# Will this change to a Trainium2 kernel pass its check?

The kernel runs 3 model parts in a row (aimv2, helium, llama1b) on the 8 cores of one Trainium2 chip. It is written with Tile and Bass and kept as a source tree under src/, which a build step joins into one file. The check builds it, runs it in the instruction-level simulator with the race detector on, and compares the outputs with a reference. The source before the change passes.

## The change

~~~diff
--- a/src/aimv2/plan.py
+++ b/src/aimv2/plan.py
@@ -9,7 +9,9 @@
     "table": ([P, TOKENS], F32),
 }
 TURNED = {"hT": ([P, KT, TOKENS], BF16)}
-SQUARES = per(TILES, "sq", [P, KT, P], BF16)
+SQUARE = ([P, KT, P], BF16)
+SQUARE0 = {"sq0": SQUARE}
+SQUARES = {f"sq{t}": SQUARE for t in range(1, TILES)}
 WEIGHTS = {
     **per(PARTS, "w1", [P, 2, STEP, P], BF16),
     "w1v": ([P, KT, P], BF16),
@@ -61,6 +63,7 @@
         self.at = {}
         self.lay(ENTRY, arena.ENTRY, arena.ENTRY_KEYS)
         self.lay(TURNED, arena.ENTRY_KEYS, arena.ENTRY_END)
+        self.lay(SQUARE0, arena.RECEIVE + (TILES + 1) * KT * P * 2, arena.RECEIVE_END)
         self.lay(SQUARES, arena.ENTRY_KEYS, arena.ENTRY_END)
         self.lay(WEIGHTS, arena.WEIGHTS1, arena.WEIGHTS1_END)
         self.lay(SOFTMAX, arena.SOFTMAX1, arena.HEADS1)
--- a/src/common/arena.py
+++ b/src/common/arena.py
@@ -18,7 +18,7 @@
 assert RECEIVE_END <= SLAB
 AIMV2 = SimpleNamespace(
     rows=(0, 1, 2, 3), q=4, k=5, v=6, table=7,
-    scores=(0, 1, 2, 3), weights=(4, 7), mix=(5, 6), project=(7, 1, 2, 3),
+    scores=(0, 1, 2, 3), weights=(4, 7), mix=(5, 6), project=(3, 1, 2, 3),
     gate=(4, 4, 6, 4), up=(5, 5, 7, 5), hidden=(0, 1), third=(4, 4, 6, 4), down=((6, 7), (2, 3), (2, 3), (2, 3)),
     fold=(2, 6, 2, 2), out=(2, 3, 3, 3),
 )
--- a/src/common/gains.py
+++ b/src/common/gains.py
@@ -1,21 +1,19 @@
 from src.common import arena
-from src.common.arena import wide
 from src.common.types import BF16, P
 RAW = {
     "entry": ("aimv2_g_a", 2, 4),
     "first": ("aimv2_g_m", 8, 1),
     "second": ("helium_g_a", 2, 8),
-    "third": ("llama1b_g_a", 8, 2),
+    "third": ("llama1b_g_a", 1, 16),
 }
 GROUPS = (("entry", "first"), ("second", "third"))
 class Gains:
     def __init__(self, arena_, at, end):
         self.raw = {}
-        self.raw["entry"], early = self.place(arena_, "entry", arena.HIDDEN1, arena.HIDDEN1_END)
-        self.raw["second"], _ = self.place(arena_, "second", early, arena.HIDDEN1_END)
-        for name in ("first", "third"):
-            self.raw[name], at = self.place(arena_, name, at, end)
-        self.end = at
+        self.raw["entry"], self.end = self.place(arena_, "entry", at, end)
+        at = arena.HIDDEN1
+        for name in ("first", "second", "third"):
+            self.raw[name], at = self.place(arena_, name, at, arena.HIDDEN1_END)
     def place(self, arena_, name, at, end):
         _, rows, step = RAW[name]
         return arena_.place(f"gain_{name}", [rows, step * P], BF16, at, end)
@@ -26,17 +24,18 @@
 def turn(k, number, which):
     nc, bank, columns, ident = k.nc, k.bank[number], getattr(k.consts, f"gains{which}"), k.consts.ident
     k.take(k.pe, number)
-    at = 0
+    at, total = 0, columns.shape[1]
     for name in GROUPS[which - 1]:
         _, rows, step = RAW[name]
         raw = k.gains.raw[name]
         steps = raw[:].rearrange("a (p b) -> a b p", b=step)
         for b in range(step):
-            inst = nc.tensor.transpose(wide(bank)[:, at : at + rows], steps[:, b, :], ident[0:rows, 0:rows])
+            one = dict(start=at == 0, stop=at + rows == total)
+            inst = nc.tensor.matmul(bank[:, at : at + rows], steps[:, b, :], ident[0:rows, 0:rows], **one)
             at += rows
     mark = k.pe.add(inst)
     k.pe.over(*(k.gains.raw[name] for name in GROUPS[which - 1]))
     k.dve.wait(mark)
-    k.give(k.dve.add(nc.vector.tensor_copy(columns[:], wide(bank)[:, 0:at])), number, f"gains{which}")
+    k.give(k.dve.add(nc.vector.tensor_copy(columns[:], bank[:, 0:total])), number, f"gains{which}")
     k.dve.over(bank)
 
--- a/src/common/stream.py
+++ b/src/common/stream.py
@@ -4,7 +4,7 @@
         self.tc, self.nc = tc, tc.nc
         self.ring = [tc.alloc_semaphore(f"load{i}") for i in range(RING)]
         self.next = 0
-    def load(self, name, loads, queue="sync", after=()):
+    def load(self, name, loads, queue="sync", after=(), cap=None):
         done, count, engine = {}, {}, getattr(self.nc, queue)
         with self.tc.tile_critical(name=name, done=done):
             if after:
@@ -14,7 +14,7 @@
                 i = self.next % RING
                 self.next += 1
                 count[i] = count.get(i, 0) + 16
-                engine.dma_start(dst, src).then_inc(self.ring[i], 16)
+                engine.dma_start(dst, src, **({"max_dma_last_dim": cap} if cap else {})).then_inc(self.ring[i], 16)
                 done.setdefault((self.ring[i], count[i]), []).append(tensor[:])
 def pieces(tensor, dst, src, step):
     n = dst.shape[1]
--- a/src/helium/loads.py
+++ b/src/helium/loads.py
@@ -12,8 +12,9 @@
     loads = [(raw, raw[:], k.ins[name][:, :].rearrange("(t p) c -> p t c", p=P)) for raw, name in ((b.cosn, "helium_cos"), (b.sinn, "helium_sin"))]
     k.stream.load("load_angles", loads)
 def load_front(k, b, after):
-    low, high = rows(k, b, 0), rows(k, b, 1)
-    k.stream.load("load_helium", [*low, *high], after=after)
+    k.stream.load("load_helium", [*rows(k, b, 0), rows(k, b, 1)[0]], after=after)
+def load_upper(k, b, after):
+    k.stream.load("load_helium_up", rows(k, b, 1)[1:], after=after)
 def load_back(k, b, after):
     src = k.ins["helium_w_o"][:, :].rearrange("(k p) c -> p k c", p=P)
     k.stream.load("load_helium_o", pieces(b.wo, b.wo[:], src, 8), after=after)
--- a/src/helium/project.py
+++ b/src/helium/project.py
@@ -9,7 +9,6 @@
     by_tile = out.rearrange("p (i j) -> p j i", j=KT)
     for j in range(KT):
         inst = k.nc.tensor.matmul(by_tile[:, j, :], a.zR[t][:, j, :], b.own[:, rows], start=j == 0, stop=False)
-    k.pe.over(a.zR[t], b.own)
     return inst
 def parts(b, t, h, cols):
     mix = (b.mixa, b.mixb)[h][t]
@@ -19,7 +18,7 @@
     for j, number in enumerate(HALVES):
         inst = residual(k, a, b, t, k.bank[number][:, 0:P], slice(j * P // KT, (j + 1) * P // KT))
     k.pe.add(inst)
-    k.pe.over(*(k.bank[number] for number in HALVES))
+    k.pe.over(a.zR[t], b.own, *(k.bank[number] for number in HALVES))
 def run_second(k, b, t):
     for j, number in enumerate(HALVES):
         inst = matmul.accumulate(k.nc, k.bank[number][:, 0:P], parts(b, t, 0, slice(j * P, (j + 1) * P)), start=False, stop=False)
@@ -45,7 +44,7 @@
     for h in range(HEADS):
         inst = matmul.accumulate(nc, out, parts(b, t, h, slice(0, OUT)), start=False, stop=h == HEADS - 1)
     n = k.pe.add(inst)
-    k.pe.over(b.mixa[t], b.mixb[t], b.wo)
+    k.pe.over(b.mixa[t], b.mixb[t], b.wo, a.zR[t], b.own)
     k.act.wait(n)
     b.at["projected", t] = k.give(k.act.add(nc.scalar.copy(b.ys[t][:], out)), number)
     k.act.over(k.bank[number], b.ys[t])
--- a/src/helium/qkv.py
+++ b/src/helium/qkv.py
@@ -10,8 +10,8 @@
     received, z = z_tile(a, t)
     if part < 2:
         k.take(k.pe, RAW[t][part])
+    k.pe.wait(*(b.at.get(("added", min(part, 1), j)) for j in range(KT)))
     if part == 0:
-        k.pe.wait(*(b.at.get(("added", j)) for j in range(KT)))
         for h in range(HEADS):
             cols = slice(h * P, (h + 1) * P)
             inst = matmul.accumulate(nc, k.bank[first][:, cols], [(column(b.wqkv, j, h * P, P), z[:, j, :]) for j in range(KT)])
--- a/src/helium/weights.py
+++ b/src/helium/weights.py
@@ -1,31 +1,32 @@
 from src.common.types import ACT, ALU, P
-from src.helium.config import GAIN, HEADS, PAIR, TILES
+from src.helium.config import GAIN, HEADS, KT, PAIR, TILES
 Q = HEADS * P
 def column(w, j, c, n):
     m, u = divmod(j, PAIR)
     first, width = (0, Q) if c < Q else (c - c % P, P)
     at = PAIR * first + u * width + c - first
     return w[:, m, at : at + n]
-def scale(k, b, lane, half, tiles):
+def scale(k, b, lane, half, part, tiles):
     tensor = (b.wqkv, b.wtwin)[half]
     k.take(lane, "gains2")
     for i in tiles:
         m, u = divmod(i, PAIR)
         gain = GAIN + 2 * i + half
         g = k.consts.gains2[:, gain : gain + 1]
-        for w in (column(tensor, i, 0, Q), tensor[:, m, PAIR * Q :].rearrange("p (s u c) -> p s u c", s=2, u=PAIR)[:, :, u, :]):
-            if lane is k.act:
-                n = lane.add(k.nc.scalar.activation(w, w, ACT.Copy, scale=g))
-            else:
-                n = lane.add(k.nc.vector.tensor_scalar(w, w, g, None, ALU.mult))
-        b.at["scaled", half, i] = n
+        w = tensor[:, m, PAIR * Q :].rearrange("p (s u c) -> p s u c", s=2, u=PAIR)[:, :, u, :] if part else column(tensor, i, 0, Q)
+        if lane is k.act:
+            n = lane.add(k.nc.scalar.activation(w, w, ACT.Copy, scale=g))
+        else:
+            n = lane.add(k.nc.vector.tensor_scalar(w, w, g, None, ALU.mult))
+        b.at["scaled", half, part, i] = n
     lane.over(tensor)
-def add_up(k, b, pairs):
-    for m in pairs:
-        k.dve.wait(*(b.at.get(("scaled", half, PAIR * m + u)) for half in range(2) for u in range(PAIR)))
-        n = k.dve.add(k.nc.vector.tensor_tensor(b.wqkv[:, m, :], b.wqkv[:, m, :], b.wtwin[:, m, :], ALU.add))
+def add_up(k, b, part):
+    cols = (slice(0, PAIR * Q), slice(PAIR * Q, 2 * PAIR * Q))[part]
+    for m in range(KT // PAIR):
+        k.dve.wait(*(b.at.get(("scaled", half, part, PAIR * m + u)) for half in range(2) for u in range(PAIR)))
+        n = k.dve.add(k.nc.vector.tensor_tensor(b.wqkv[:, m, cols], b.wqkv[:, m, cols], b.wtwin[:, m, cols], ALU.add))
         for u in range(PAIR):
-            b.at["added", PAIR * m + u] = n
+            b.at["added", part, PAIR * m + u] = n
     k.dve.over(b.wqkv, b.wtwin)
 def twice(k, b):
     for i, raw in enumerate((b.cosn, b.sinn)):
--- a/src/llama1b/enter.py
+++ b/src/llama1b/enter.py
@@ -1,6 +1,6 @@
 from src.common import consts, norms
 from src.common.arena import LLAMA1B
-from src.common.types import ALU, CORES, P
+from src.common.types import ALU, P
 from src.llama1b.config import EPS, GAIN, KT, SEQS, STAT
 BANK = LLAMA1B.chain
 def pick(k, b, c):
@@ -16,14 +16,13 @@
     k.give(k.act.add(nc.scalar.copy(c.xs[:], bank[:, 0 : 2 * SEQS].rearrange("p (j c) -> p j c", j=2))), BANK)
     k.act.over(bank, c.xs)
 def send(k, c):
-    k.exchange.gather(c.xR[:], c.xs[:], "R p j c -> S p R j c")
+    k.exchange.gather(c.xR[:], c.xs[:], "R (i v) j c -> S (R i) v j c", v=KT // 2)
 def gain(k, c):
-    columns = k.consts.gains2[:, GAIN : GAIN + KT].rearrange("p (j r) -> p r j", j=2).unsqueeze(3).to_broadcast([P, CORES, 2, SEQS])
-    out = c.xg[:].rearrange("p (r j) b -> p r j b", j=2)[:, :, :, 0:SEQS]
+    columns = k.consts.gains2[:, GAIN : GAIN + KT].unsqueeze(2).to_broadcast([P, KT, SEQS])
+    x, out = c.xR[:].rearrange("p v j c -> p (v j) c"), c.xg[:, :, 0:SEQS]
     k.take(k.dve, "llama tables")
-    c.at["gained"] = k.dve.add(k.nc.vector.tensor_tensor(out, c.xR[:], columns, ALU.mult))
+    c.at["gained"] = k.dve.add(k.nc.vector.tensor_tensor(out, x, columns, ALU.mult))
     k.dve.over(c.xg)
-    x = c.xR[:].rearrange("p r j c -> p (r j) c")
     c.at["squared"] = k.dve.add(k.nc.vector.tensor_tensor(c.sq[:], x, x, ALU.mult))
     k.dve.over(c.xR, c.sq)
 def sums(k, c):
--- a/src/llama1b/loads.py
+++ b/src/llama1b/loads.py
@@ -6,17 +6,16 @@
     n = SEQS // 2
     both = [(c.kc[i], c.kc[i][:], src[:, i * n : (i + 1) * n]) for i in range(2)] if which == "k" else pieces(c.vc, c.vc[:], src, n)
     k.stream.load("load_cache", [both[i] for i in halves], after=after)
-def pairs(ap):
-    return ap.rearrange("(r p j) c -> p r (j c)", p=P, j=2)
+def together(ap):
+    return ap.rearrange("(p u) c -> p u c", p=P)
 def load_queries(k, c, after):
-    k.stream.load("load_llama1b", [(c.wq, c.wq[:].rearrange("p (r j) c -> p r (j c)", j=2), pairs(k.ins["llama1b_w_q"][:, :]))], after=after)
+    k.stream.load("load_llama1b", [(c.wq, c.wq[:], together(k.ins["llama1b_w_q"][:, :]))], after=after, cap=1024)
 def load_angles(k, c):
     raws = ((c.cosn, "cos"), (c.sinn, "sin"))
     k.stream.load("load_llama1b_a", [(raw, raw[:], k.ins[f"llama1b_{name}"][0:1, :].to_broadcast([P, 32])) for raw, name in raws])
 def load_front(k, c, after):
-    ins = k.ins
-    loads = [(c.wkv, c.wkv[:, :, i, :, :].rearrange("p r j c -> p r (j c)"), pairs(ins[f"llama1b_w_{name}"][:, :])) for i, name in enumerate("kv")]
-    k.stream.load("load_llama1b", loads, after=after)
+    loads = [(c.wkv, c.wkv[:, i, :, :], together(k.ins[f"llama1b_w_{name}"][:, :])) for i, name in enumerate("kv")]
+    k.stream.load("load_llama1b", loads, after=after, cap=512)
 def load_back(k, c, after):
     src = k.ins["llama1b_w_o"][:, :].rearrange("(k p) c -> p k c", p=P)
     k.stream.load("load_llama1b_o", pieces(c.wo, c.wo[:], src, 8), after=after)
--- a/src/llama1b/plan.py
+++ b/src/llama1b/plan.py
@@ -8,7 +8,7 @@
     "vc": ([P, SEQS, TILES, HEAD], BF16),
 }
 FRONT_A = {"wq": ([P, KT, HEADS * HEAD], BF16)}
-FRONT_B = {"wkv": ([P, CORES, 2, 2, HEAD], BF16)}
+FRONT_B = {"wkv": ([P, 2, KT, HEAD], BF16)}
 BACK = {"wo": ([P, KT, OUT], BF16)}
 EARLY = {
     "cosn": ([P, 32], BF16),
@@ -39,7 +39,7 @@
     "rsum": ([P, 3], F32),
     "rinv": ([P, 1], F32),
 }
-RECEIVE = {"xR": ([P, CORES, 2, SEQS], BF16), "mixR": ([P, CORES, 2, SEQS], BF16), "yN": ([SEQS, CORES, OUT], BF16)}
+RECEIVE = {"xR": ([P, KT // 2, 2, SEQS], BF16), "mixR": ([P, CORES, 2, SEQS], BF16), "yN": ([SEQS, CORES, OUT], BF16)}
 class Plan(Places):
     def __init__(self, arena_, work_at, receive_at):
         super().__init__(arena_, "l_")
--- a/src/llama1b/qkv.py
+++ b/src/llama1b/qkv.py
@@ -23,7 +23,7 @@
         k.take(k.pe, BANK)
         k.pe.wait(c.at["gained"])
     for first in range(part * KT // 2, (part + 1) * KT // 2, GROUPS):
-        for cols, weights in ((slice(0, q), lambda i: c.wq[:, i, :]), (slice(q, COLUMNS), lambda i: c.wkv[:, i // 2, :, i % 2, :])):
+        for cols, weights in ((slice(0, q), lambda i: c.wq[:, i, :]), (slice(q, COLUMNS), lambda i: c.wkv[:, :, i, :])):
             for g in range(GROUPS):
                 i, rows = first + g, slice(g * GROUP, (g + 1) * GROUP)
                 one = dict(start=i == g and cols.start == 0, stop=i >= KT - GROUPS and cols.start == q)
--- a/src/schedule.py
+++ b/src/schedule.py
@@ -58,7 +58,7 @@
     divide, weights = a_att.divide, a_att.weights
     project, send_x1 = a_project.run, a_project.send
     gain = lambda lane, w, tiles: (a_up.gains, a, lane, w, tiles)
-    scale = lambda lane, half, tiles: (h_weights.scale, b, lane, half, tiles)
+    scale = lambda lane, half, part, tiles: (h_weights.scale, b, lane, half, part, tiles)
     sq, up, sums, roots = a_up.squares, a_up.products, a_up.sums, a_up.roots
     halve, activate, multiply, turn, down, send_down = a_up.halve, a_up.activate, a_up.multiply, a_up.turn, a_down.run, a_down.send
     queries, keys, values = a_qkv.copy_queries, a_qkv.copy_keys, a_qkv.copy_values
@@ -71,17 +71,15 @@
         (divide, a, 2), (weights, a, 2), (warm, 6, 1), (copy, a, 2, act), (exponents, a, 0), (mix, a, 2), (send_mix, a, 2),
         (divide, a, 3), (weights, a, 3), (warm, 5, 2), (copy, a, 3, dve), (mix, a, 3),
         (gains.turn, 4, 2), (divide, a, 0), gain(dve, a.wg, range(1)), (warm, 4, 1),
-        (project, a, 1), (send_x1, a, 1), (send_mix, a, 3), (weights, a, 0), (copy, a, 0, act), gain(dve, a.wg, range(1, 5)), (warm, 4, 2), (mix, a, 0),
-        (project, a, 2), (send_x1, a, 2), (h_loads.load_front, b, [a.x1s[2]]), gain(dve, a.wg, range(5, 8)), gain(act, a.wu, range(4)), (warm, 4, 6),
+        (project, a, 1), (send_x1, a, 1), (h_loads.load_front, b, [a.x1s[1]]), (weights, a, 0), (copy, a, 0, act), gain(dve, a.wg, range(1, 5)), (warm, 4, 2), (mix, a, 0),
+        (project, a, 2), (send_x1, a, 2), gain(dve, a.wg, range(5, 8)), gain(act, a.wu, range(4)), (warm, 4, 6),
         (sq, a, 1, dve), gain(dve, a.wu, range(4, 8)),
         (up, a, 1, 0, range(4)), (sums, a, 1), (roots, a, 1), (up, a, 1, 0, range(4, 8)), (halve, a, 1), (activate, a, 1), (up, a, 1, 1), (multiply, a, 1),
-        (turn, a, 1), (down, a, 1, dve, act), (send_down, a, 1), (project, a, 3), (send_x1, a, 3), (send_mix, a, 0),
-        (sq, a, 2, dve), (up, a, 2, 0), (h_weights.twice, b), (sums, a, 2), (roots, a, 2), scale(dve, 0, range(3)), (halve, a, 2), (activate, a, 2),
-        (up, a, 2, 1), (sq, a, 3, act), scale(dve, 0, (3, 4)), (multiply, a, 2), (h_weights.angles, b, (4, 5)), (warm, 2, 3), (turn, a, 2),
-        scale(act, 1, range(4)), scale(dve, 0, (5, 6, 7)), (warm, 2, 1),
-        (a_fold.run, a, 1), (a_fold.send, a, 1), (h_loads.load_back, b, [a.ys[1]]), (project, a, 0), scale(dve, 1, (5, 6, 7)), (down, a, 2, act, act),
-        (send_down, a, 2), scale(act, 1, (4,)), (h_weights.add_up, b, (0, 1)), (up, a, 3, 0), (sums, a, 3), (roots, a, 3),
-        (h_weights.add_up, b, (3, 2)), (halve, a, 3), (activate, a, 3), (up, a, 3, 1), (send_x1, a, 0), (l_loads.load_queries, c, [a.ys[1]]), (multiply, a, 3), (warm, 7, 1),
+        (turn, a, 1), (down, a, 1, dve, act), (send_down, a, 1), (h_loads.load_upper, b, [a.dns[1]]),
+        (sq, a, 2, dve), (up, a, 2, 0), (h_weights.twice, b), (sums, a, 2), (roots, a, 2), scale(act, 1, 0, range(3)), scale(dve, 0, 0, range(3)), (halve, a, 2), (activate, a, 2),
+        (up, a, 2, 1), scale(dve, 0, 0, (3, 4)), (multiply, a, 2), (h_weights.angles, b, (4, 5)), (warm, 2, 2), (l_qkv.tables, c),
+        (a_fold.run, a, 1), (a_fold.send, a, 1), (turn, a, 2), scale(act, 1, 0, range(3, 8)), scale(dve, 0, 0, (5, 6, 7)), scale(dve, 0, 1, range(8)), (h_weights.add_up, b, 0),
+        (down, a, 2, act, act), (send_down, a, 2), (send_mix, a, 3), (send_mix, a, 0), scale(dve, 1, 1, range(8)), (h_weights.add_up, b, 1),
     ]
 def helium(k, a, b, c):
     act, dve = k.act, k.dve
@@ -91,33 +89,31 @@
     swap, values, table, rotate = h_qkv.swap, h_qkv.values, h_norm.table, h_qkv.rotate
     mix = lambda t, h: [(h_att.mix, b, t, h), (h_att.send, b, t, h)]
     return [
-        (sq, a, b, 0, act),
+        (sq, a, b, 0, act), (h_loads.load_back, b, [a.zR[0]]), (l_loads.load_front, c, [a.zR[0]]),
         (products, a, b, 0, 0), (rounded, b, 0, 0), (sums, b, 0), (roots, b, 0), (products, a, b, 0, 1), (swap, b, 0, 0),
         (products, a, b, 0, 2), (rounded, b, 0, 1), (rotate, b, 0, 0), (swap, b, 0, 1), (values, b, 0), (spread, b, 0), (table, b, 0), (rotate, b, 0, 1),
-        (warm, 4, 3),
-        (scores, b, 0, 0), (scores, b, 0, 1), (exponents, b, 0, 0), (exponents, b, 0, 1), (warm, 5, 5),
-        (divide, b, 0, 0), (divide, b, 0, 1), (weights, b, 0, 0, dve), (weights, b, 0, 1, act), (warm, 5, 1), *mix(0, 0), *mix(0, 1), (fold, a, 2), (send_z, a, 2), (turn, a, 3),
-        (down, a, 3, dve, act), (a_up.squares, a, 0, act), (up, a, 0, 0), (a_up.sums, a, 0), (a_up.roots, a, 0), (a_up.halve, a, 0), (a_up.activate, a, 0),
-        (up, a, 0, 1), (send_down, a, 3), (a_up.multiply, a, 0), (a_fold.all_rows, a, 1, act, 3),
+        (a_project.run, a, 3), (a_project.send, a, 3),
+        (scores, b, 0, 0), (scores, b, 0, 1), (exponents, b, 0, 0), (exponents, b, 0, 1), (fold, a, 2), (warm, 5, 2), (a_up.squares, a, 3, act),
+        (divide, b, 0, 0), (divide, b, 0, 1), (weights, b, 0, 0, dve), (weights, b, 0, 1, act), (warm, 5, 1), *mix(0, 0), *mix(0, 1), (send_z, a, 2), (l_loads.load_queries, c, [b.mixa[0]]),
+        (up, a, 3, 0), (a_up.sums, a, 3), (a_up.roots, a, 3), (a_up.halve, a, 3), (a_up.activate, a, 3), (up, a, 3, 1), (a_up.multiply, a, 3), (a_fold.all_rows, a, 1, act, 3),
         (h_project.run, a, b, 0),
-        (sq, a, b, 1, dve), (l_enter.pick, b, c), (l_enter.send, c), (l_loads.load_front, c, [c.xs]), (l_loads.load_cache, c, "k", [0, 1], [c.xs]), (products, a, b, 1, 0), (rounded, b, 1, 0), (sums, b, 1), (roots, b, 1),
+        (sq, a, b, 1, dve), (l_enter.pick, b, c), (l_enter.send, c), (l_loads.load_cache, c, "k", [0, 1], [c.xs]),
+        (turn, a, 3), (down, a, 3, dve, act), (send_down, a, 3), (products, a, b, 1, 0), (rounded, b, 1, 0), (sums, b, 1), (roots, b, 1),
         (products, a, b, 1, 1), (swap, b, 1, 0), (products, a, b, 1, 2), (rounded, b, 1, 1), (rotate, b, 1, 0), (swap, b, 1, 1), (values, b, 1),
-        (spread, b, 1), (table, b, 1), (rotate, b, 1, 1), (fold, a, 3), (send_z, a, 3),
-        (scores, b, 1, 0), (scores, b, 1, 1), (turn, a, 0), (l_qkv.tables, c),
-        (l_enter.gain, c), (l_loads.load_cache, c, "v", [0, 1], [c.xR]), (l_loads.load_back, c, [c.xR]), (exponents, b, 1, 0), (exponents, b, 1, 1),
+        (spread, b, 1), (table, b, 1), (rotate, b, 1, 1), (a_project.run, a, 0), (a_project.send, a, 0),
+        (scores, b, 1, 0), (scores, b, 1, 1), (exponents, b, 1, 0), (exponents, b, 1, 1), (a_up.squares, a, 0, act),
+        (l_enter.gain, c), (l_loads.load_cache, c, "v", [0, 1], [c.xR]), (l_loads.load_back, c, [c.xR]),
         (l_qkv.products, c, 0), (l_enter.sums, c), (l_enter.roots, c), (l_qkv.scale_tables, c), (divide, b, 1, 0), (divide, b, 1, 1),
-        (l_qkv.products, c, 1), (l_qkv.rotate, c), (weights, b, 1, 0, act), (weights, b, 1, 1, act), keys[0], keys[1], keys[2], *mix(1, 0), *mix(1, 1),
-        (l_scores.spread, c), keys[3], (l_scores.scores, c), (l_scores.exponents, c),
-        (sq, a, b, 2, dve), (products, a, b, 2, 0), (rounded, b, 2, 0), (products, a, b, 2, 1), (sums, b, 2), (roots, b, 2), (l_scores.divide, c),
-        (swap, b, 2, 0), (products, a, b, 2, 2), (l_mix.turn, c), (rounded, b, 2, 1), (rotate, b, 2, 0), (values, b, 2), (spread, b, 2), (swap, b, 2, 1), (table, b, 2),
-        (rotate, b, 2, 1),
-        (h_project.send, b, 0), (outputs.store_y0, a, 1), (outputs.store_y1, b, 0), (l_mix.values, c), (scores, b, 2, 0), (scores, b, 2, 1), (l_mix.lift, c), (l_mix.send, c), (exponents, b, 2, 0),
-        (down, a, 0, act, act), (a_fold.turn_rows, a, 2, 1), (send_down, a, 0), (exponents, b, 2, 1), (divide, b, 2, 0),
-        (weights, b, 2, 0, act), (divide, b, 2, 1), (a_fold.copy_rows, a, 2, dve, 1), *mix(2, 0), (weights, b, 2, 1, dve),
-        (warm, 2, 1), *mix(2, 1), (warm, 2, 1),
-        (h_project.run, a, b, 1), (h_project.send, b, 1), (outputs.store_y0, a, 2),
-        (l_project.run, b, c), (outputs.send_y2, c), (fold, a, 0), (h_project.run_first, a, b, 2), (h_project.run_second, b, 2), (a_fold.rows, a, 0), (a_fold.send_rows, a, 0),
-        (h_project.run_half, b, 2, 0), (h_project.send_half, b, 0), (h_project.run_half, b, 2, 1), (h_project.send_half, b, 1),
+        (l_qkv.products, c, 1), (l_qkv.rotate, c), (weights, b, 1, 0, act), (weights, b, 1, 1, act), (fold, a, 3), (send_z, a, 3), *mix(1, 0), *mix(1, 1),
+        keys[0], keys[1], (l_scores.spread, c), keys[2], keys[3], (l_scores.scores, c), (l_scores.exponents, c),
+        (up, a, 0, 0), (a_up.sums, a, 0), (a_up.roots, a, 0), (l_scores.divide, c), (a_up.halve, a, 0), (a_up.activate, a, 0), (up, a, 0, 1), (l_mix.turn, c),
+        (sq, a, b, 2, dve), (products, a, b, 2, 0), (rounded, b, 2, 0), (l_mix.values, c), (a_up.multiply, a, 0), (products, a, b, 2, 1), (sums, b, 2), (roots, b, 2),
+        (swap, b, 2, 0), (l_mix.lift, c), (l_mix.send, c), (products, a, b, 2, 2), (rounded, b, 2, 1), (rotate, b, 2, 0), (values, b, 2), (spread, b, 2), (swap, b, 2, 1), (table, b, 2),
+        (rotate, b, 2, 1), (turn, a, 0), (h_project.send, b, 0), (outputs.store_y0, a, 1), (outputs.store_y1, b, 0),
+        (scores, b, 2, 0), (scores, b, 2, 1), (exponents, b, 2, 0), (down, a, 0, act, act), (send_down, a, 0), (exponents, b, 2, 1), (divide, b, 2, 0), (divide, b, 2, 1),
+        (h_project.run, a, b, 1), (weights, b, 2, 0, act), (weights, b, 2, 1, dve), *mix(2, 0), *mix(2, 1), (h_project.send, b, 1),
+        (a_fold.all_rows, a, 2, dve, 1), (outputs.store_y0, a, 2), (l_project.run, b, c), (outputs.send_y2, c), (fold, a, 0), (a_fold.rows, a, 0), (a_fold.send_rows, a, 0),
+        (h_project.run_first, a, b, 2), (h_project.run_second, b, 2), (h_project.run_half, b, 2, 0), (h_project.send_half, b, 0), (h_project.run_half, b, 2, 1), (h_project.send_half, b, 1),
         (a_fold.all_rows, a, 3, dve, 0), (outputs.close,), (outputs.store_last, a, b, c),
     ]
 
~~~

## Review

The diff adds a placement for sq0 in src/aimv2/plan.py at arena.RECEIVE plus (TILES + 1) * KT * P * 2, inside the receive region, and changes the project bank of tile 0 from 7 to 3. This look reads src/common/arena.py, named by the diff, to ask where RECEIVE, HIDDEN1, ENTRY and the weights lie and which offsets they overlap.

~~~text
$ cat -n src/common/arena.py | sed -n '1,80p'
1	from types import SimpleNamespace
2	from src.common.types import BF16, F32, P
3	SLAB = 207 * 1024
4	BANKS = 8
5	K = 1024
6	ENTRY, ENTRY_KEYS, ENTRY_END = 0, 16 * K, 24 * K
7	WEIGHTS1, WEIGHTS1_END = 24 * K, 49 * K
8	WORK1, WORK1_END = 49 * K, 88 * K
9	SOFTMAX1 = WORK1
10	HEADS1 = WORK1 + 8 * K
11	HIDDEN1, HIDDEN1_END = WORK1 + 12 * K, WORK1 + 12 * K + 7040
12	DOWN1 = WORK1_END - 11 * K
13	WEIGHTS2, WEIGHTS2_END = 88 * K, 112 * K
14	TWIN2, TWIN2_END = WEIGHTS2 + 8 * K, WEIGHTS2 + 16 * K
15	WORK2, WORK2_END = 112 * K, 132 * K
16	CONSTS, CONSTS_END = 132 * K, 136 * K
17	RECEIVE, RECEIVE_END = 136 * K, 206 * K
18	assert RECEIVE_END <= SLAB
19	AIMV2 = SimpleNamespace(
20	    rows=(0, 1, 2, 3), q=4, k=5, v=6, table=7,
21	    scores=(0, 1, 2, 3), weights=(4, 7), mix=(5, 6), project=(7, 1, 2, 3),
22	    gate=(4, 4, 6, 4), up=(5, 5, 7, 5), hidden=(0, 1), third=(4, 4, 6, 4), down=((6, 7), (2, 3), (2, 3), (2, 3)),
23	    fold=(2, 6, 2, 2), out=(2, 3, 3, 3),
24	)
25	HELIUM = SimpleNamespace(
26	    norm=(1, 0), raw=((6, 7), (6, 7), (4, 5)), swapped=(4, 5, 7), scores=((6, 7), (6, 7), (4, 5)), weights=(0, 1), project=(2, 5), halves=(7, 6),
27	)
28	LLAMA1B = SimpleNamespace(chain=3, qkv=2, past=2, values=2, keys=(6, 4, 5, 2))
29	class Arena:
30	    def __init__(self, nc, stack):
31	        self.nc = nc
32	        self.slab = stack.enter_context(nc.sbuf_tensor("slab", [P, SLAB // 2], BF16))
33	        self.base = nc.sbuf_base - SLAB
34	        self.bank = [stack.enter_context(nc.psum_tensor(f"bank{i}", [P, 512], F32)) for i in range(BANKS)]
35	        self.used = {}
36	    def place(self, name, shape, dtype, at, end=SLAB):
37	        size = 2 if dtype == BF16 else 4
38	        for n in shape[1:]:
39	            size *= n
40	        assert at % 64 == 0 and at + size <= end, (name, at, size, end)
41	        tensor = self.nc.alloc_sbuf_tensor_at(name, list(shape), dtype, offset=self.base + at)
42	        self.used[name] = (at, at + size)
43	        return tensor, -(-(at + size) // 64) * 64
44	    def lay(self, places, at, end, prefix=""):
45	        out = {}
46	        for name, (shape, dtype) in places.items():
47	            out[name], at = self.place(prefix + name, shape, dtype, at, end)
48	        return out, at
49	def wide(bank):
50	    return bank.bitcast(BF16)
~~~

The lines of src/common/arena.py set ENTRY_KEYS 16 K, ENTRY_END 24 K, HIDDEN1 61 K with a 7040-byte end, and RECEIVE 136 K to 206 K; they do not show the tenants. This look reads src/aimv2/plan.py, changed by the diff: which tiles lie in the entry, hidden and receive regions beside sq0 and the squares?

~~~text
$ cat -n src/aimv2/plan.py | sed -n '1,80p'
1	from src.aimv2.config import HIDDEN, KT, PARTS, STEP, TILES, TOKENS
2	from src.common import arena
3	from src.common.places import Places, per
4	from src.common.types import BF16, CORES, F32, P
5	ENTRY = {
6	    **per(TILES, "x", [P, KT * P], BF16),
7	    **per(2, "junk", [P, KT * P], BF16),
8	    "diag": ([P, 2, TILES, P], BF16),
9	    "table": ([P, TOKENS], F32),
10	}
11	TURNED = {"hT": ([P, KT, TOKENS], BF16)}
12	SQUARES = per(TILES, "sq", [P, KT, P], BF16)
13	WEIGHTS = {
14	    **per(PARTS, "w1", [P, 2, STEP, P], BF16),
15	    "w1v": ([P, KT, P], BF16),
16	    "wo": ([P, KT, P], BF16),
17	    "wg": ([P, KT, HIDDEN], BF16),
18	    "wu": ([P, KT, HIDDEN], BF16),
19	    "wd": ([P, 3, KT * P], BF16),
20	}
21	SOFTMAX = {**per(TILES, "P", [P, TOKENS], BF16), **per(TILES, "PT", [P, TILES, P], BF16)}
22	HEADS = {
23	    "qT": ([P, TOKENS], BF16),
24	    "kT": ([P, TOKENS], BF16),
25	    "v": ([P, TILES, P], BF16),
26	}
27	ROWS = {
28	    **per(2, "tanh", [P, HIDDEN], F32),
29	    **per(2, "gate", [P, HIDDEN], F32),
30	    **per(2, "hid", [P, HIDDEN], BF16),
31	}
32	WORK = {
33	    "xs": ([P, TILES, P], BF16),
34	    **per(TILES, "mixs", [P, P], BF16),
35	    **per(TILES, "x1f", [P, P], F32),
36	    **per(TILES, "x1s", [P, P], BF16),
37	    **per(TILES, "ys", [P, P], BF16),
38	    **per(TILES, "yn", [P, P], BF16),
39	    "ssq": ([P, TILES], F32),
40	    "r": ([P, TILES], F32),
41	    "high": ([P, TILES], BF16),
42	    "low": ([P, TILES], F32),
43	    **per(TILES, "nmax", [P, 1], F32),
44	    **per(TILES, "rsum", [P, 1], F32),
45	    **per(TILES, "rinv", [P, 1], F32),
46	    **per(TILES, "mean", [P, 1], F32),
47	    **per(TILES, "rh", [P, 1], F32),
48	    **per(TILES, "c", [P, 1], F32),
49	}
50	DOWN = {**per(TILES, "dns", [P, KT, P], BF16), **per(TILES, "hidT", [P, 3, P], BF16)}
51	RECEIVE = {
52	    **per(TILES, "mixR", [P, CORES, P], BF16),
53	    **per(TILES, "x1R", [P, CORES, P], BF16),
54	    **per(TILES, "dnR", [P, CORES, P], BF16),
55	    **per(TILES - 1, "zR", [P, CORES, P], BF16),
56	    **per(TILES, "yN", [P, CORES, P], BF16),
57	}
58	class Plan(Places):
59	    def __init__(self, arena_):
60	        super().__init__(arena_, "a_")
61	        self.at = {}
62	        self.lay(ENTRY, arena.ENTRY, arena.ENTRY_KEYS)
63	        self.lay(TURNED, arena.ENTRY_KEYS, arena.ENTRY_END)
64	        self.lay(SQUARES, arena.ENTRY_KEYS, arena.ENTRY_END)
65	        self.lay(WEIGHTS, arena.WEIGHTS1, arena.WEIGHTS1_END)
66	        self.lay(SOFTMAX, arena.SOFTMAX1, arena.HEADS1)
67	        self.lay(HEADS, arena.HEADS1, arena.HIDDEN1)
68	        self.lay(ROWS, arena.HIDDEN1, arena.HIDDEN1_END)
69	        self.lay(WORK, arena.HIDDEN1_END, arena.DOWN1)
70	        self.lay(DOWN, arena.DOWN1, arena.WORK1_END)
71	        self.receive_end = self.receive(RECEIVE, arena.RECEIVE, arena.RECEIVE_END)
~~~

src/aimv2/plan.py lays the receive order mixR, x1R, dnR, zR, yN from RECEIVE, so with 2 K per tile sq0 likely falls in x1R1; squares 1 to 3 now start at ENTRY_KEYS. The diff also rewrites the shape entries of wkv and xR in src/llama1b/plan.py: what lies there, and does any llama1b tile reach the entry or receive bytes?

~~~text
$ cat -n src/llama1b/plan.py | sed -n '1,70p'
1	from src.common import arena
2	from src.common.places import Places, per
3	from src.common.types import BF16, CORES, F32, P
4	from src.llama1b.config import GROUP, HEAD, HEADS, KT, OUT, PAIRS, PAST, QUARTERS, ROWS, SEQS, TILES
5	CACHE = {
6	    **per(2, "kc", [P, SEQS // 2, TILES, HEAD], BF16),
7	    "keysT": ([P, PAIRS, PAST], BF16),
8	    "vc": ([P, SEQS, TILES, HEAD], BF16),
9	}
10	FRONT_A = {"wq": ([P, KT, HEADS * HEAD], BF16)}
11	FRONT_B = {"wkv": ([P, CORES, 2, 2, HEAD], BF16)}
12	BACK = {"wo": ([P, KT, OUT], BF16)}
13	EARLY = {
14	    "cosn": ([P, 32], BF16),
15	    "sinn": ([P, 32], BF16),
16	    "xs": ([P, 2, SEQS], BF16),
17	    "ownT": ([SEQS, QUARTERS, P], BF16),
18	    "mixq": ([P, QUARTERS, HEAD], BF16),
19	    "trigr": ([P, 2, 2, 32], F32),
20	}
21	TURN_A = {"turnA": ([P, HEADS + 1, HEAD], F32), "vnew": ([SEQS, HEAD], BF16)}
22	TURN_B = {"turnB": ([P, HEADS + 1, HEAD], F32), "knew": ([P, SEQS], BF16)}
23	TURNED = {"turned": ([P, HEADS + 1, HEAD], BF16)}
24	SPREAD = {
25	    "spread": ([P, PAIRS * GROUP], BF16),
26	    "trig": ([P, 2, 2, 32], F32),
27	    "vparts": ([P, HEAD], BF16),
28	}
29	TAIL = {
30	    "sq": ([P, KT, SEQS], BF16),
31	    "xg": ([P, KT, GROUP], BF16),
32	    "weights": ([P, PAST + SEQS], BF16),
33	    "weightsT": ([P, TILES, ROWS], BF16),
34	    "mixs": ([P, 2, SEQS], BF16),
35	    "ys": ([SEQS, OUT], BF16),
36	    "mean": ([P, 1], F32),
37	    "r": ([P, 1], F32),
38	    "nmax": ([P, 3], F32),
39	    "rsum": ([P, 3], F32),
40	    "rinv": ([P, 1], F32),
41	}
42	RECEIVE = {"xR": ([P, CORES, 2, SEQS], BF16), "mixR": ([P, CORES, 2, SEQS], BF16), "yN": ([SEQS, CORES, OUT], BF16)}
43	class Plan(Places):
44	    def __init__(self, arena_, work_at, receive_at):
45	        super().__init__(arena_, "l_")
46	        self.at = {}
47	        self.lay(CACHE, arena.ENTRY, arena.ENTRY_END)
48	        self.lay(FRONT_A, arena.TWIN2, arena.TWIN2_END)
49	        self.lay(SPREAD, self.lay(FRONT_B, arena.WEIGHTS1, arena.WEIGHTS1 + 4 * arena.K), arena.WEIGHTS1 + 6 * arena.K)
50	        self.lay(BACK, arena.RECEIVE, arena.RECEIVE + 8 * arena.K)
51	        self.lay(EARLY, work_at, arena.WORK2_END)
52	        rows = arena.HIDDEN1
53	        self.lay(TURN_A, rows, rows + 1408)
54	        self.lay(TURN_B, rows + 2 * 1408, rows + 3 * 1408)
55	        self.lay(TURNED, rows + 4 * 1408, rows + 4 * 1408 + 704)
56	        self.lay(TAIL, self.receive(RECEIVE, receive_at, arena.RECEIVE_END), arena.SLAB)
~~~

src/llama1b/plan.py lays CACHE from ENTRY to ENTRY_END over the squares, wo over RECEIVE to RECEIVE + 8 K, wq over TWIN2 and wkv over the first 4 K of WEIGHTS1. The base class Places and the take, give, over and wait calls of the diff are not printed yet: where do they stand, and what sizes stand in the configs?

~~~text
$ grep -rnE 'def (over|take|give|wait|add|lay|receive|per|warm|gather|send|tell|load|z_tile|squares)\b|^(SEQS|TILES|HEAD|KT|PAST|PAIRS|OUT|GROUP|HEADS|GAIN|HIDDEN|PAIR|STEP|PARTS|QUARTERS|TOKENS|CORES)\b|^class ' src
src/aimv2/norm.py:21:def squares(k, p, t):
src/aimv2/config.py:1:TOKENS, WIDTH, HEAD, HIDDEN = 512, 1024, 128, 352
src/aimv2/config.py:2:TILES = TOKENS // 128
src/aimv2/config.py:4:KT = WIDTH // 128
src/aimv2/config.py:5:PARTS, STEP = 2, 4
src/aimv2/project.py:17:def send(k, p, t):
src/aimv2/plan.py:22:HEADS = {
src/aimv2/plan.py:58:class Plan(Places):
src/aimv2/fold.py:15:def send(k, p, t):
src/aimv2/attention.py:30:def send(k, p, t):
src/aimv2/mlp_down.py:21:def send(k, p, t):
src/aimv2/mlp_up.py:15:def squares(k, p, t, lane):
src/common/warm.py:1:def warm(k, number, n):
src/common/arena.py:29:class Arena:
src/common/arena.py:44:    def lay(self, places, at, end, prefix=""):
src/common/gains.py:11:class Gains:
src/common/gains.py:22:def load(k, name):
src/common/core.py:5:class Core(Lanes):
src/common/core.py:15:    def take(self, lane, *names):
src/common/core.py:24:    def give(self, mark, *names):
src/common/stream.py:2:class Stream:
src/common/stream.py:7:    def load(self, name, loads, queue="sync", after=()):
src/common/lanes.py:4:class Mark:
src/common/lanes.py:14:class Lane:
src/common/lanes.py:20:    def add(self, inst):
src/common/lanes.py:24:    def wait(self, *marks):
src/common/lanes.py:31:    def over(self, *tensors):
src/common/lanes.py:33:class Lanes:
src/common/consts.py:22:class Consts:
src/common/places.py:1:def per(n, name, shape, dtype):
src/common/places.py:3:class Places:
src/common/places.py:6:    def lay(self, places, at, end):
src/common/places.py:14:    def receive(self, places, at, end):
src/common/exchange.py:5:class Exchange:
src/common/exchange.py:16:    def gather(self, received, sent, pattern, **sizes):
src/common/types.py:9:CORES = 8
src/build.py:43:class Module:
src/build.py:158:def load(name):
src/llama1b/mix.py:59:def send(k, c):
src/llama1b/config.py:1:SEQS, WIDTH, HEAD, HEADS, PAST = 16, 2048, 64, 4, 512
(59 lines in all)
~~~

The look at src/llama1b/plan.py shows that CACHE, wkv, wo and the turn tiles of llama1b reuse bytes of the aimv2 plan. The diff imports nothing new there, so the base in src/common/places.py, imported by src/aimv2/plan.py line 3, is read: are overlapping tiles tied by any wait at placement, and how is a receive tile laid?

~~~text
$ cat -n src/common/places.py | sed -n '1,60p'
1	def per(n, name, shape, dtype):
2	    return {f"{name}{i}": (shape, dtype) for i in range(n)}
3	class Places:
4	    def __init__(self, arena_, prefix):
5	        self.arena, self.prefix = arena_, prefix
6	    def lay(self, places, at, end):
7	        tensors, at = self.arena.lay(places, at, end, self.prefix)
8	        for name, tensor in tensors.items():
9	            if name[-1].isdigit():
10	                self.__dict__.setdefault(name[:-1], []).append(tensor)
11	            else:
12	                self.__dict__[name] = tensor
13	        return at
14	    def receive(self, places, at, end):
15	        before = set(map(id, self.all_tensors()))
16	        at = self.lay(places, at, end)
17	        self.received = [t for t in self.all_tensors() if id(t) not in before]
18	        return at
19	    def all_tensors(self):
20	        out = []
21	        for name, value in self.__dict__.items():
22	            if name not in ("arena", "prefix", "received"):
23	                out += value if isinstance(value, list) else [value] if hasattr(value, "dtype") else []
24	        return out
~~~

src/common/places.py ties nothing at placement, so sq0 at RECEIVE plus 10 K relies on explicit waits or on Tile. The grep for wait, add and over of the diff put those methods in src/common/lanes.py. Does over clear or order a tile whose bytes another tile shares, and what do marks wait on?

~~~text
$ cat -n src/common/lanes.py | sed -n '1,60p'
1	from contextlib import contextmanager
2	from dataclasses import dataclass
3	@dataclass(frozen=True)
4	class Mark:
5	    lane: "Lane"
6	    section: int
7	    n: int
8	def flat(marks):
9	    for m in marks:
10	        if isinstance(m, tuple):
11	            yield from flat(m)
12	        elif m is not None:
13	            yield m
14	class Lane:
15	    def __init__(self, tc, engine, name):
16	        self.engine, self.sem = engine, tc.alloc_semaphore(name)
17	        self.n, self.section, self.done = 0, 0, None
18	    def begin(self, section, done):
19	        self.n, self.section, self.done = 0, section, done
20	    def add(self, inst):
21	        inst.then_inc(self.sem, 1)
22	        self.n += 1
23	        return Mark(self, self.section, self.n)
24	    def wait(self, *marks):
25	        last = {}
26	        for m in flat(marks):
27	            if m.section == self.section and m.n > last.get(m.lane.sem.num, m).n - 1:
28	                last[m.lane.sem.num] = m
29	        for m in last.values():
30	            self.engine.wait_ge(m.lane.sem, m.n)
31	    def over(self, *tensors):
32	        self.done.setdefault((self.sem, self.n), []).extend(t[:] for t in tensors)
33	class Lanes:
34	    def __init__(self, tc):
35	        nc = tc.nc
36	        self.tc, self.sections = tc, 0
37	        self.touched = {}
38	        self.pe = Lane(tc, nc.tensor, "pe")
39	        self.act = Lane(tc, nc.scalar, "act")
40	        self.dve = Lane(tc, nc.vector, "dve")
41	        self.pool = Lane(tc, nc.gpsimd, "pool")
42	        self.all = (self.pe, self.act, self.dve, self.pool)
43	    @contextmanager
44	    def section(self, name):
45	        self.sections += 1
46	        self.touched.clear()
47	        done = {}
48	        for lane in self.all:
49	            lane.begin(self.sections, done)
50	        with self.tc.tile_critical(name=name, done=done):
51	            yield
52	            for lane in self.all:
53	                if lane.n:
54	                    lane.over(*self.touched.values())
~~~

The same grep puts take and give in src/common/core.py line 5 onward, and the diff changes a bank number in project=(3, 1, 2, 3). What does a take wait for, and would a bank taken twice before its give be caught?

~~~text
$ cat -n src/common/core.py | sed -n '1,60p'
1	from src.common.arena import Arena
2	from src.common.consts import Consts
3	from src.common.lanes import Lanes
4	from src.common.stream import Stream
5	class Core(Lanes):
6	    def __init__(self, tc, ins, outs, stack):
7	        super().__init__(tc)
8	        self.nc, self.ins, self.outs = tc.nc, ins, outs
9	        self.arena = Arena(tc.nc, stack)
10	        self.bank = self.arena.bank
11	        self.consts = Consts(self.arena, self.touched)
12	        self.stream = Stream(tc)
13	        self.exchange = None
14	        self.held, self.busy = {}, set()
15	    def take(self, lane, *names):
16	        self.wait_for(lane, *names)
17	        for name in names:
18	            if isinstance(name, int):
19	                assert name not in self.busy, f"bank {name} is still in use"
20	                self.busy.add(name)
21	    def wait_for(self, lane, *names):
22	        assert not self.busy & set(names), f"of banks {names} one is still in use"
23	        lane.wait(*(self.held.get(name) for name in names))
24	    def give(self, mark, *names):
25	        for name in names:
26	            self.held[name] = mark
27	            self.busy.discard(name)
28	        return mark
~~~

The grep also names src/common/exchange.py with gather, which the diff calls with the new pattern "R (i v) j c -> S (R i) v j c" on xR and xs. How does gather write the receive tiles, and which semaphores does it count?

~~~text
$ cat -n src/common/exchange.py | sed -n '1,60p'
1	from contextlib import contextmanager
2	from concourse import mybir
3	from src.common.types import CORES, EVERYONE
4	NODE = 128
5	class Exchange:
6	    def __init__(self, tc, handle):
7	        self.tc, self.cc = tc, handle
8	        self.free = list(handle.sems)
9	        self.sent, self.count, self.sources = self.free.pop(0), 0, []
10	    def broadcast(self, received, sent, **pattern):
11	        sem = self.free.pop(0)
12	        inc = self.cc.remote_dma_broadcast_einops(received, sent, remote_sem=sem, local_sem=self.sent, **pattern)
13	        self.count += self.tc.nc.gpsimd.remote_dma_broadcast_local_sem_inc
14	        self.sources.append(sent)
15	        self.cc.wait_inc(sem, inc, acquire=[received])
16	    def gather(self, received, sent, pattern, **sizes):
17	        self.broadcast(received, sent, repeat=pattern, sizes=sizes or None)
18	    def scatter(self, received, sent, pattern):
19	        self.broadcast(received, sent, rearrange=pattern)
20	    def close(self):
21	        self.cc.wait_inc(self.sent, self.count, acquire_for_writing=self.sources, block_collective=True)
22	    def store(self, pairs):
23	        for arm in self.tc.SwitchCoreId([mybir.EngineType.SP], n=NODE):
24	            if arm.logical % CORES == 0:
25	                for dst, src in pairs:
26	                    self.tc.nc.sync.dma_start(dst, src)
27	@contextmanager
28	def opened(tc, buffers, count):
29	    with tc.collective(replica_groups=EVERYONE, shared_outs=[b[:] for b in buffers], sems=count) as handle:
30	        yield Exchange(tc, handle)
~~~

src/common/lanes.py drops marks of other sections and gives Tile done lists through over; core.take asserts on busy banks; exchange.gather gives each receive its own semaphore. Where do load and send steps stand in src/schedule.py, changed by the diff?

~~~text
$ cat -n src/schedule.py | sed -n '1,75p'
1	from contextlib import ExitStack
2	from src import outputs
3	from src.aimv2 import attention as a_att
4	from src.aimv2 import fold as a_fold
5	from src.aimv2 import loads as a_loads
6	from src.aimv2 import mlp_down as a_down
7	from src.aimv2 import mlp_up as a_up
8	from src.aimv2 import norm as a_norm
9	from src.aimv2 import plan as a_plan
10	from src.aimv2 import project as a_project
11	from src.aimv2 import qkv as a_qkv
12	from src.common import arena, consts, exchange, gains
13	from src.common.core import Core
14	from src.common.play import CUT, play
15	from src.common.warm import warm
16	from src.helium import attention as h_att
17	from src.helium import loads as h_loads
18	from src.helium import norm as h_norm
19	from src.helium import plan as h_plan
20	from src.helium import project as h_project
21	from src.helium import qkv as h_qkv
22	from src.helium import weights as h_weights
23	from src.llama1b import cache as l_cache
24	from src.llama1b import enter as l_enter
25	from src.llama1b import loads as l_loads
26	from src.llama1b import mix as l_mix
27	from src.llama1b import plan as l_plan
28	from src.llama1b import project as l_project
29	from src.llama1b import qkv as l_qkv
30	from src.llama1b import scores as l_scores
31	def run(tc, ins, outs):
32	    with ExitStack() as stack:
33	        k = Core(tc, ins, outs, stack)
34	        a = a_plan.Plan(k.arena)
35	        b = h_plan.Plan(k.arena, a.receive_end)
36	        c = l_plan.Plan(k.arena, b.work_end, b.receive_end)
37	        k.gains = gains.Gains(k.arena, k.consts.end, arena.CONSTS_END)
38	        with exchange.opened(tc, a.received + b.received + c.received, 32) as k.exchange, tc.manual_schedule():
39	            play(k, "enter", enter(k, a, b, c))
40	            play(k, "aimv2", aimv2(k, a, b, c))
41	            play(k, "helium", helium(k, a, b, c))
42	def enter(k, a, b, c):
43	    dve = k.dve
44	    turn, copy, squares = a_norm.turn, a_norm.copy, a_norm.squares
45	    return [
46	        (a_loads.load_entry, a),
47	        (consts.first,), (warm, 7, 3), CUT,
48	        (consts.rest,), (h_weights.constants, b), CUT,
49	        (a_loads.load_mlp, a), (a_loads.load_own, a), (h_project.load_own, b), (h_loads.load_angles, b), (l_loads.load_angles, c),
50	        (warm, 7, 4), (turn, a, 0), (copy, a, 0, dve), (squares, a, 0), (warm, 7, 3), CUT,
51	        (gains.turn, 7, 1), (warm, 7, 1), CUT,
52	        (turn, a, 1), (copy, a, 1, dve), (squares, a, 1), (turn, a, 2), (copy, a, 2, dve), (squares, a, 2), (warm, 7, 1),
53	        (turn, a, 3), (copy, a, 3, dve), (squares, a, 3), (warm, 7, 4), (a_norm.roots, a),
54	    ]
55	def aimv2(k, a, b, c):
56	    act, dve = k.act, k.dve
57	    scores, exponents, copy, mix, send_mix = a_att.scores, a_att.exponents, a_att.copy, a_att.mix, a_att.send
58	    divide, weights = a_att.divide, a_att.weights
59	    project, send_x1 = a_project.run, a_project.send
60	    gain = lambda lane, w, tiles: (a_up.gains, a, lane, w, tiles)
61	    scale = lambda lane, half, tiles: (h_weights.scale, b, lane, half, tiles)
62	    sq, up, sums, roots = a_up.squares, a_up.products, a_up.sums, a_up.roots
63	    halve, activate, multiply, turn, down, send_down = a_up.halve, a_up.activate, a_up.multiply, a_up.turn, a_down.run, a_down.send
64	    queries, keys, values = a_qkv.copy_queries, a_qkv.copy_keys, a_qkv.copy_values
65	    return [
66	        (a_qkv.gains_qk, a), (a_qkv.gains_v, a), (a_norm.diagonals, a), (a_qkv.products_qk, a),
67	        (a_qkv.products_v, a, range(6)), (queries, a, 1, 1), (keys, a), (queries, a, 2, 2),
68	        (scores, a, 1), (a_qkv.products_v, a, (6, 7)), (scores, a, 2), (scores, a, 3), (exponents, a, 1), (values, a),
69	        (queries, a, 0, 1), (scores, a, 0), (exponents, a, 2),
70	        (warm, 4, 2), (divide, a, 1), (weights, a, 1), (exponents, a, 3), (warm, 5, 2), (copy, a, 1, dve), (mix, a, 1), (send_mix, a, 1),
71	        (divide, a, 2), (weights, a, 2), (warm, 6, 1), (copy, a, 2, act), (exponents, a, 0), (mix, a, 2), (send_mix, a, 2),
72	        (divide, a, 3), (weights, a, 3), (warm, 5, 2), (copy, a, 3, dve), (mix, a, 3),
73	        (gains.turn, 4, 2), (divide, a, 0), gain(dve, a.wg, range(1)), (warm, 4, 1),
74	        (project, a, 1), (send_x1, a, 1), (send_mix, a, 3), (weights, a, 0), (copy, a, 0, act), gain(dve, a.wg, range(1, 5)), (warm, 4, 2), (mix, a, 0),
75	        (project, a, 2), (send_x1, a, 2), (h_loads.load_front, b, [a.x1s[2]]), gain(dve, a.wg, range(5, 8)), gain(act, a.wu, range(4)), (warm, 4, 6),
~~~

src/schedule.py lines 38 to 41 play three lists of steps under manual_schedule, and the diff moves loads in them and changes their after tiles. The diff now starts the helium front after x1s[1], the upper part after dns[1], wo after zR[0] and wq after mixa[0]. Over which older bytes does the plan of src/helium lay the helium targets?

~~~text
$ cat -n src/helium/plan.py | sed -n '1,80p'
1	from src.common import arena
2	from src.common.places import Places, per
3	from src.common.types import BF16, CORES, F32, P
4	from src.helium.config import COLUMNS, HEADS, KT, OUT, OUT_KT, PAIR, TILES
5	WEIGHTS = {
6	    "wqkv": ([P, KT // PAIR, PAIR * COLUMNS], BF16),
7	    "wtwin": ([P, KT // PAIR, PAIR * COLUMNS], BF16),
8	    "wo": ([P, OUT_KT, OUT], BF16),
9	}
10	WORK = {
11	    "cosn": ([P, TILES, 64], BF16),
12	    "sinn": ([P, TILES, 64], BF16),
13	    "twice": ([P, 2, TILES, 64, 2], BF16),
14	    "angles": ([P, 2, TILES * P], BF16),
15	    "onesf": ([P, P], F32),
16	    "qkT": ([P, HEADS + 1, TILES * P], BF16),
17	    "v": ([P, TILES, P], BF16),
18	    "own": ([P, OUT // KT], BF16),
19	    **per(TILES, "diag", [P, P], F32),
20	    **per(2, "qkb", [P, 3 * P], BF16),
21	    **per(TILES, "mixsa", [P, P], BF16),
22	    **per(TILES, "mixsb", [P, P], BF16),
23	    **per(TILES - 1, "ys", [P, OUT], BF16),
24	    **per(2, "half", [P, P], BF16),
25	    **per(TILES, "mean", [P, 1], F32),
26	    **per(TILES, "r", [P, 1], F32),
27	    **per(TILES, "rq", [P, 1], F32),
28	    **per(TILES * HEADS, "shift", [P, 1], F32),
29	    **per(TILES * HEADS, "nmax", [P, 1], F32),
30	    **per(TILES * HEADS, "rsum", [P, 1], F32),
31	    **per(TILES * HEADS, "rinv", [P, 1], F32),
32	}
33	SOFTMAX = {**per(3, "P", [P, TILES * P], BF16), **per(3, "PT", [P, TILES, P], BF16)}
34	FOURTH = {"P3": ([P, TILES * P], BF16), "PT3": ([P, TILES, P], BF16)}
35	SQUARES = per(2, "sq", [P, KT, P], BF16)
36	ROTARY = {"turnA": ([P, 3, P], F32), "turnB": ([P, 3, P], F32)}
37	KEYS = {"turnK": ([P, P], F32)}
38	RECEIVE = {
39	    **per(TILES, "mixa", [P, CORES, P], BF16),
40	    **per(TILES, "mixb", [P, CORES, P], BF16),
41	    **per(TILES - 1, "yN", [P, CORES, OUT], BF16),
42	    **per(2, "halfN", [P, CORES, P], BF16),
43	}
44	class Plan(Places):
45	    def __init__(self, arena_, receive_at):
46	        super().__init__(arena_, "h_")
47	        self.at = {}
48	        self.lay(WEIGHTS, arena.WEIGHTS2, arena.WEIGHTS2_END)
49	        self.work_end = self.lay({**WORK, **KEYS}, arena.WORK2, arena.WORK2_END)
50	        self.lay(ROTARY, self.lay(SOFTMAX, arena.SOFTMAX1, arena.HEADS1), arena.HEADS1)
51	        self.lay(FOURTH, arena.WEIGHTS1 + 6 * arena.K, arena.WEIGHTS1 + 8 * arena.K)
52	        self.lay(SQUARES, arena.HEADS1, arena.HIDDEN1)
53	        self.receive_end = self.receive(RECEIVE, receive_at, arena.RECEIVE_END)
~~~

src/helium/plan.py lays wqkv, wtwin and wo from WEIGHTS2, clear of the aimv2 plan; wq shares wtwin. src/llama1b/plan.py lines 52 to 55 lay turnA, vnew, turnB, knew and turned over the ROWS bytes, and the diff moves up, halve and activate of tile 0 behind l_qkv.rotate. Which ROWS buffer do tile 0 steps use, and what orders them?

~~~text
$ cat -n src/aimv2/mlp_up.py | sed -n '1,80p'
1	from src.aimv2.config import EPS, GAIN_M, HID, HIDDEN, KT, STAT, turn_of
2	from src.common import norms
3	from src.common.arena import AIMV2, wide
4	from src.common.types import ACT, ALU, P
5	GATE, UP, TURN = AIMV2.gate, AIMV2.up, AIMV2.hidden
6	def gains(k, p, lane, w, tiles):
7	    for i in tiles:
8	        g = k.consts.gains1[:, GAIN_M + i : GAIN_M + i + 1]
9	        if lane is k.act:
10	            n = lane.add(k.nc.scalar.activation(w[:, i, :], w[:, i, :], ACT.Copy, scale=g))
11	        else:
12	            n = lane.add(lane.engine.tensor_scalar(w[:, i, :], w[:, i, :], g, None, ALU.mult))
13	        p.at["gained", id(w), i] = n
14	    lane.over(w)
15	def squares(k, p, t, lane):
16	    p.at["squared", t] = norms.square(k, lane, p.sq[t][:], p.x1R[t][:])
17	    lane.over(p.x1R[t], p.sq[t])
18	def products(k, p, t, part, tiles=range(KT)):
19	    nc, (number, w) = k.nc, ((GATE[t], p.wg), (UP[t], p.wu))[part]
20	    bank = k.bank[number]
21	    if tiles[0] == 0:
22	        k.take(k.pe, number)
23	    for j in tiles:
24	        k.pe.wait(p.at.get(("gained", id(w), j)))
25	        inst = nc.tensor.matmul(bank[:, 0:HIDDEN], p.x1R[t][:, j, :], w[:, j, :], start=j == 0, stop=j == KT - 1)
26	    p.at["multiplied", t, part] = k.pe.add(inst)
27	    k.pe.over(p.x1R[t], w, bank)
28	def sums(k, p, t):
29	    p.at["summed", t] = norms.sums(k, TURN[turn_of(t) % 2], p.sq[t], STAT, p.at["squared", t])
30	def roots(k, p, t):
31	    p.at["rooted", t] = norms.root(k, TURN[turn_of(t) % 2], p.mean[t], p.rh[t], 4 * EPS, p.at["summed", t])
32	def halve(k, p, t):
33	    k.dve.wait(p.at["rooted", t])
34	    p.at["halved", t] = k.dve.add(k.nc.vector.scalar_tensor_tensor(p.c[t][:], p.rh[t][:], 2.0, p.rh[t][:], ALU.mult, ALU.mult))
35	    k.dve.over(p.rh[t], p.c[t])
36	def activate(k, p, t):
37	    nc, i = k.nc, turn_of(t) % 2
38	    gate = k.bank[GATE[t]]
39	    k.take(k.act, ("tanh", i))
40	    k.act.wait(p.at["multiplied", t, 0], p.at["rooted", t])
41	    n = k.act.add(nc.scalar.activation(p.tanh[i][:], gate[:, 0:HIDDEN], ACT.Tanh, scale=p.rh[t][:]))
42	    k.act.over(p.rh[t])
43	    k.take(k.dve, ("gate", i))
44	    k.dve.wait(n)
45	    n = k.dve.add(nc.vector.scalar_tensor_tensor(p.gate[i][:], p.tanh[i][:], 1.0, gate[:, 0:HIDDEN], ALU.add, ALU.mult))
46	    p.at["gated", t] = k.give(n, GATE[t], ("tanh", i))
47	    k.dve.over(gate, p.tanh[i], p.gate[i])
48	def multiply(k, p, t):
49	    nc, i = k.nc, turn_of(t) % 2
50	    up = k.bank[UP[t]]
51	    k.take(k.dve, ("hid", i))
52	    k.dve.wait(p.at["multiplied", t, 1], p.at["gated", t], p.at["halved", t])
53	    for j, (first, w) in enumerate(HID):
54	        cols = slice(first, first + w)
55	        n = k.dve.add(nc.vector.scalar_tensor_tensor(p.hid[i][:, cols], up[:, cols], p.c[t][:], p.gate[i][:, cols], ALU.mult, ALU.mult))
56	        p.at["hidden", t, j] = n
57	    k.give(n, UP[t], ("gate", i))
58	    k.dve.over(up, p.gate[i], p.c[t], p.hid[i])
59	def turn(k, p, t):
60	    nc, i = k.nc, turn_of(t) % 2
61	    for j, (first, w) in enumerate(HID):
62	        number = (TURN[i], TURN[1 - i], AIMV2.third[t])[j]
63	        out = wide(k.bank[number])[0:w, 0:P]
64	        k.take(k.pe, number)
65	        k.pe.wait(p.at["hidden", t, j])
66	        n = k.pe.add(nc.tensor.transpose(out, p.hid[i][:, first : first + w], k.consts.ident[:]))
67	        k.act.wait(n)
68	        p.at["turned", t, j] = k.give(k.act.add(nc.scalar.copy(p.hidT[t][0:w, j, :], out)), number)
69	        k.act.over(k.bank[number], p.hidT[t])
70	    k.give(n, ("hid", i))
71	    k.pe.over(p.hid[i])
~~~

turn_of picks buffer 0 or 1, so the lines do not fix which one tile 0 uses, since its definition in src/aimv2/config.py was not printed; that stays open. The diff also moves l_qkv.tables into the aimv2 list, and a wait in another section skips its mark. This look reads src/llama1b/qkv.py: who writes and reads trigr, turnA, turnB, vnew, and when?

~~~text
$ cat -n src/llama1b/qkv.py | sed -n '1,80p'
1	from src.common.arena import LLAMA1B
2	from src.common.types import ACT, ALU, P
3	from src.llama1b.config import COLUMNS, GROUP, GROUPS, HEAD, HEADS, KT
4	BANK = LLAMA1B.qkv
5	N = HEADS + 1
6	def tables(k, c):
7	    g, pool = k.nc.gpsimd, k.pool
8	    for i, sign in enumerate((-1.0, 1.0)):
9	        pool.add(g.tensor_copy(c.trig[:, 0, i, :], c.cosn[:]))
10	        n = pool.add(g.tensor_scalar(c.trig[:, 1, i, :], c.sinn[:], sign, None, ALU.mult))
11	    c.at["trig"] = n
12	    pool.add(g.memset(c.ownT[:], 0.0))
13	    pool.add(g.memset(c.xg[:], 0.0))
14	    k.give(pool.add(g.memset(c.spread[:], 0.0)), "llama tables")
15	    pool.over(c.cosn, c.sinn, c.trig, c.spread, c.ownT, c.xg)
16	def scale_tables(k, c):
17	    k.act.wait(c.at["rooted"], c.at["trig"])
18	    c.at["trigr"] = k.act.add(k.nc.scalar.activation(c.trigr[:], c.trig[:], ACT.Copy, scale=c.r[:]))
19	    k.act.over(c.r, c.trig, c.trigr)
20	def products(k, c, part):
21	    nc, bank, q = k.nc, k.bank[BANK], HEADS * HEAD
22	    if part == 0:
23	        k.take(k.pe, BANK)
24	        k.pe.wait(c.at["gained"])
25	    for first in range(part * KT // 2, (part + 1) * KT // 2, GROUPS):
26	        for cols, weights in ((slice(0, q), lambda i: c.wq[:, i, :]), (slice(q, COLUMNS), lambda i: c.wkv[:, i // 2, :, i % 2, :])):
27	            for g in range(GROUPS):
28	                i, rows = first + g, slice(g * GROUP, (g + 1) * GROUP)
29	                one = dict(start=i == g and cols.start == 0, stop=i >= KT - GROUPS and cols.start == q)
30	                inst = nc.tensor.matmul(bank[rows, cols], c.xg[:, i, :], weights(i), **one)
31	    c.at["multiplied"] = k.pe.add(inst)
32	    k.pe.over(c.xg, c.wq, c.wkv, bank)
33	def rotate(k, c):
34	    nc, dve, bank = k.nc, k.dve, k.bank[BANK]
35	    heads = bank[:, 0 : N * HEAD].rearrange("b (h s e) -> b h s e", h=N, s=2)
36	    cos = c.trigr[:, 0, :, :].unsqueeze(1).to_broadcast([P, N, 2, 32])
37	    turnA, turnB = (x[:].rearrange("b h (s e) -> b h s e", s=2) for x in (c.turnA, c.turnB))
38	    dve.wait(c.at["multiplied"], c.at["trigr"])
39	    dve.add(nc.vector.tensor_tensor(turnA, heads, cos, ALU.mult))
40	    for s in range(2):
41	        sin = c.trigr[:, 1, s, :].unsqueeze(1).to_broadcast([P, N, 32])
42	        n = dve.add(nc.vector.tensor_tensor(turnB[:, :, s, :], heads[:, :, 1 - s, :], sin, ALU.mult))
43	    dve.wait(n)
44	    c.at["rotated"] = dve.add(nc.vector.tensor_tensor(c.turned[:], c.turnA[:], c.turnB[:], ALU.add))
45	    n = dve.add(nc.vector.tensor_scalar(c.vparts[:], bank[:, N * HEAD : COLUMNS], c.r[:], None, ALU.mult))
46	    c.at["vparts"] = k.give(n, BANK)
47	    dve.over(k.bank[BANK], c.r, c.trigr, c.vparts, c.turnA, c.turnB, c.turned)
~~~

src/llama1b/qkv.py shows tables on pool writing trig, spread, ownT and xg without an explicit wait, and rotate on DVE writing turnA, turnB and turned; the writer of vnew was not shown. Still open are turn_of, the cut of sections in src/common/play.py, and the remaining bank orders. Does the changed kernel pass the check?

## Verdict

1. sq0 leaves ENTRY_KEYS. RECEIVE holds four mixR and four x1R tiles of 2 K, so an offset of 5 x 2 K is x1R1. Its readers in src/aimv2/mlp_up.py, squares and products of tile 1, stand in the aimv2 list; squares of tile 0 stand in the helium list. They are likely ordered.
2. vc covers 16 K to 24 K, while sq1 to sq3 now cover 16 K to 22 K. The vc load has c.xR as its after tile. Before it in the lists, halve of tile 3 waits for rooted, which takes the summed mark of sq3. The load is likely ordered behind sq3; sq0 no longer lies there.
3. wqkv, wtwin and wo lie at 88 K to 112 K, away from aimv2 tiles, so earlier loads overwrite none of those. wq overwrites wtwin after mixa[0], likely behind add_up part 1.
4. The xR pattern gives row (R*16+i)*16 + v*2 + j, which matches together() and the gain of step 16. The three gains take 256 + 2048 + 4096 = 6400 of 7040 bytes.
5. Heaviest risk: activate and multiply of tile 0 now run after rotate has written turnA, turnB and turned over tanh0, gate0 and hid0, and vnew, which shares tanh0 with turnA, is likely still to be read. Buffer 1 is safe; turn_of was not read, likely (t - 1) modulo 4, giving buffer 1. This stays open, weighed as safe.
6. Also open: the pool writes of tables over w1v, play.py, and several bank orders. They likely hold.

Forecast: passes.

## The check

~~~text
tile_stack_aimv2_helium_llama1b.py: 45 modules, 1738 lines
Relative error of output 0 in the simulator: 3.684e-03
Relative error of output 1 in the simulator: 6.046e-03
Relative error of output 2 in the simulator: 7.658e-03
1 passed
~~~

## What the pass rests on

The changed kernel passed, which does not show why. The diff moved sq0 off the bytes of vc, and the vc load now stands between squares and sums of tile 0. Before sq0 is put back, src/common/play.py, imported by src/schedule.py line 14, is read: does play order a load against lane steps, or only by its after tiles?

~~~text
$ cat -n src/common/play.py | sed -n '1,60p'
1	CUT = "cut"
2	OUTSIDE = ("send", "store", "load", "close")
3	def play(k, name, steps):
4	    inside, count = [], 0
5	    def flush():
6	        nonlocal count
7	        if inside:
8	            with k.section(f"{name}{count}"):
9	                for fn, *args in inside:
10	                    fn(k, *args)
11	            inside.clear()
12	            count += 1
13	    for step in steps:
14	        if step == CUT:
15	            flush()
16	        elif step[0].__name__.split("__")[-1].startswith(OUTSIDE):
17	            flush()
18	            step[0](k, *step[1:])
19	        else:
20	            inside.append(step)
21	    flush()
~~~

One open item is the ROWS buffer of tile 0. src/aimv2/mlp_up.py line 1 imports turn_of from src/aimv2/config.py. Which index does turn_of give for tile 0, and does it keep tanh, gate and hid of tile 0 off turnA, turnB and turned of llama1b?

~~~text
$ cat -n src/aimv2/config.py | sed -n '1,30p'
1	TOKENS, WIDTH, HEAD, HIDDEN = 512, 1024, 128, 352
2	TILES = TOKENS // 128
3	ORDER = (1, 2, 3, 0)
4	KT = WIDTH // 128
5	PARTS, STEP = 2, 4
6	EPS = 1e-05
7	SCALE = 0.088388348
8	GAIN_M = 8
9	HID = ((0, 128), (128, 128), (256, 96))
10	STAT = 0
11	def turn_of(t):
12	    return ORDER.index(t)
~~~

The diff changed src/common/stream.py, where a load such as that of vc takes its after tiles. How does load turn its after tiles into a wait in the changed source, and what does it say to Tile of the destination bytes?

~~~text
$ cat -n src/common/stream.py | sed -n '1,30p'
1	RING = 12
2	class Stream:
3	    def __init__(self, tc):
4	        self.tc, self.nc = tc, tc.nc
5	        self.ring = [tc.alloc_semaphore(f"load{i}") for i in range(RING)]
6	        self.next = 0
7	    def load(self, name, loads, queue="sync", after=(), cap=None):
8	        done, count, engine = {}, {}, getattr(self.nc, queue)
9	        with self.tc.tile_critical(name=name, done=done):
10	            if after:
11	                engine.keepalive_nop([engine.lower_ap(t[:]) for t in after])
12	                done[self.ring[self.next % RING], 16] = [t[:] for t in after]
13	            for tensor, dst, src in loads:
14	                i = self.next % RING
15	                self.next += 1
16	                count[i] = count.get(i, 0) + 16
17	                engine.dma_start(dst, src, **({"max_dma_last_dim": cap} if cap else {})).then_inc(self.ring[i], 16)
18	                done.setdefault((self.ring[i], count[i]), []).append(tensor[:])
19	def pieces(tensor, dst, src, step):
20	    n = dst.shape[1]
21	    return [(tensor, dst[:, i : min(i + step, n)], src[:, i : min(i + step, n)]) for i in range(0, n, step)]
~~~

src/common/play.py cuts a section at each load, so squares of tile 0 and its sums fall in different sections with the vc load between; turn_of gives tile 0 index 3, hence ROWS buffer 1, off turnA, turnB and turned. Ahead of its DMAs, the text of load names only its after tiles. What comes of sq0 when it is laid at 22 K, under vc?

The placement of sq0 outside the cache bytes guards its contents. In src/schedule.py squares of tile 0 come before the vc load and sums of tile 0 come after it. With sq0 at ENTRY_KEYS + 3 * 2 K = 22 K, it shares 22 K to 24 K with vc. The cache rows then overwrite the squares before sums reads them, whatever waits the load keeps. The kernel should fail as a bad read: the bytes that sums reads through sq0 were last written through vc.

~~~diff
--- a/src/aimv2/plan.py
+++ b/src/aimv2/plan.py
@@ -63,7 +63,7 @@
         self.at = {}
         self.lay(ENTRY, arena.ENTRY, arena.ENTRY_KEYS)
         self.lay(TURNED, arena.ENTRY_KEYS, arena.ENTRY_END)
-        self.lay(SQUARE0, arena.RECEIVE + (TILES + 1) * KT * P * 2, arena.RECEIVE_END)
+        self.lay(SQUARE0, arena.ENTRY_KEYS + (TILES - 1) * KT * P * 2, arena.ENTRY_END)
         self.lay(SQUARES, arena.ENTRY_KEYS, arena.ENTRY_END)
         self.lay(WEIGHTS, arena.WEIGHTS1, arena.WEIGHTS1_END)
         self.lay(SOFTMAX, arena.SOFTMAX1, arena.HEADS1)
~~~

Bad read: the check should report the read of a_sq0 by the tensor engine in sums of tile 0 as potentially conflicting with l_vc or uninitialized, since the vc load would have written 22 K to 24 K last.

~~~text
tile_stack_aimv2_helium_llama1b.py: 45 modules, 1738 lines
E   concourse.bass_interp.WorkerFailure: Worker process crashed during simulation: 1 (exit code 1), 3 (exit code 1), 4 (exit code 1), 5 (exit code 1), 6 (exit code 1), 7 (exit code 1), 8 (exit code 1)
E   Worker 1 raised RuntimeError: Attempt to read data for sbuf tensor timed_kernel/a_sq0_118 (id: 31) accessed memory that's potentially conflicting with
E     - timed_kernel/l_vc_307 (debug: Some(OpDebugInfo(OpDebugInfoData { op_name: None, tensorizer_id: None, filename: Some("tile_stack_aimv2_helium_llama1b.py"), lineno: Some(56), bass_funcname: Some("common_arena__Arena.place"), kernel_name: Some("test_tile_stack_aimv2_helium_llama1b:timed_kernel"), 
E    [len(self.mem_ids) = 255]
E   caused by RuntimeError: in instruction I-2069: OpDebugInfo(OpDebugInfoData { op_name: None, tensorizer_id: None, filename: Some("tile_stack_aimv2_helium_llama1b.py"), lineno: Some(303), bass_funcname: Some("common_matmul__accumulate"), kernel_name: Some("test_tile_stack_aimv2_helium_llama1b:timed_kernel"), 
E   (The other workers' errors are in this exception's `raised`, and on stderr.)
1 failed
~~~

## Why

In the changed src/schedule.py, the load of vc stands between squares of tile 0, which writes sq0, and sums of tile 0, which reads it. The changed src/aimv2/plan.py lays sq0 at RECEIVE + 10 K, on the bytes of x1R1, while vc covers 16 K to 24 K. With sq0 laid at 22 K instead, worker 1 stopped in common_matmul__accumulate on a read of a_sq0 that potentially conflicted with l_vc. That run bears out the placement away from vc. It does not isolate what orders the new sq0 against x1R1, nor the moved loads, banks and gains. In these runs, aimv2 squares kept off the bytes of vc, or written and summed before its load in the schedule, held; squares under vc, with that load between their write and their sum, failed.

Read before the verdict: src/common/arena.py:1-80, src/aimv2/plan.py:1-80, src/llama1b/plan.py:1-70, src/common/places.py:1-60, src/common/lanes.py:1-60, src/common/core.py:1-60, src/common/exchange.py:1-60, src/schedule.py:1-75, src/helium/plan.py:1-80, src/aimv2/mlp_up.py:1-80, src/llama1b/qkv.py:1-80.
